# Will this change to a Trainium2 kernel pass its check?

The kernel runs 3 model parts in a row (wan, longf, mobilellm) on the 8 cores of one Trainium2 chip. It is written with Tile and Bass and kept as a source tree under src/, which a build step joins into one file. The check builds it, runs it in the instruction-level simulator with the race detector on, and compares the outputs with a reference. The source before the change passes.

## The change

~~~diff
--- a/src/wan/layer.py
+++ b/src/wan/layer.py
@@ -92,11 +92,12 @@
     k, v, small = keys(ctx), values(ctx, clear_first), after_keys(ctx, res)
     play((k, 1), (small, 1), (k, HEADS + 1), (v, 1), (k, None), (small, 1), (v, None), (queries(ctx), None), (small, None))
     ctx.stream.hold(net, ctx.hello, ctx.arrivals[-1])
-    drain(source_positions(ctx))
+    own = [mod.own_part(ctx, f"w_mod_b.{c}", 7 * c) for c in range(2)]
+    drain(source_positions(ctx), own[0])
     ctx.stream.hold(net, ctx.source_sent, sent=True)
     ctx.vecs["wan"].turn(TURN)
     proj.query_scale(ctx, "q", ctx.q_sums, a["qstat"], a["qstat_in"], a["rq"])
-    own, gate, keep = [mod.own_part(ctx, f"w_mod_b.{c}", 7 * c) for c in range(2)], thirds(ctx), source_norm(ctx)
+    gate, keep, heat = thirds(ctx), source_norm(ctx), warming(ctx, 1, 2, 2, 2)
     for t in ctx.arrivals[:3]:
         net.land(t, nc.tensor)
     k_tiles = [a["k_own"], *ctx.k_in]
@@ -110,7 +111,8 @@
     play((look, 2))
     for t in ctx.arrivals[3:]:
         net.land(t, nc.tensor)
-    for beside in ([(own[0], 1)], [(own[0], 2)], [(own[0], 1)], [], [], [(gate, 1)], [(out[0], 1)], *[[(out[0], 1)]] * 4, [(out[0], 2)], [(out[0], 1), (query[0], 1)]):
+    for beside in ([], [], [], [], [(keep, 1)], [(keep, 1)], [(keep, 1), (out[0], 1)], [(gate, 1), (out[0], 1)], [(keep, None), (out[0], 1)],
+                   [(out[0], 1)], [(out[0], 1), (heat, 1)], [(out[0], 2), (heat, 1)], [(out[0], 1), (heat, 1), (query[0], 1)]):
         play((look, 1), *beside, (look, 1))
     ctx.stream.until("w_cq.1")
     ctx.stream.then(net, "w_o0.2", "w_mod_b.1")
@@ -122,7 +124,7 @@
     norm = [ffn.norm(ctx, xb2[t], h2[t], 4 * t) for t in range(2)]
     up = [ffn.up(ctx, t, h2[t]) for t in range(2)]
     heat = warming(ctx, 7, 2, 2, 2, 5, 9)
-    play((keep, None), (query[0], 2), (out[1], 1), (query[0], 3), (seek[0], 2), (out[1], 1), (seek[0], 2), (out[1], 1), (own[1], 2), (heat, 1),
+    play((query[0], 2), (out[1], 1), (query[0], 3), (seek[0], 2), (out[1], 1), (seek[0], 2), (out[1], 1), (own[1], 2), (heat, 1),
          (seek[0], 1), (out[1], 1), (own[1], 2), (seek[0], 1), (out[1], 1))
     ctx.stream.then(net, "w_o1.2", "w_up.1")
     play((heat, 1), (seek[0], 1), (out[1], 1), (seek[0], 1), (out[1], 1), (seek[0], 1), (out[1], 1))
~~~

## Review

The diff puts own[0], the own_part for w_mod_b.0, into the drain call of source_positions, after it in the argument list, spreads source_norm (keep) over the attention loop, and adds warming(ctx, 1, 2, 2, 2). Read around the hunks in src/wan/layer.py: where do keep, gate, out, look and heat stand relative to the stream holds?

~~~text
$ cat -n src/wan/layer.py | sed -n '76,150p'
76	    mod.bias(ctx, 0)
77	    mod.bias(ctx, 2)
78	    yield
79	    mod.land(ctx, 2, ctx.nc.tensor)
80	    mod.bias(ctx, 1)
81	    yield
82	def source_norm(ctx):
83	    yield from source.finish(ctx, ctx.source_sent)
84	    ctx.net.owe("source")
85	    yield
86	def run(ctx, clear_first, fetch_more, prepare, part_done):
87	    a, net, nc = ctx.arena, ctx.net, ctx.nc
88	    ctx.mods_sent = []
89	    ctx.k_in, ctx.v_in, ctx.sums = [a.next("k_in") for _ in range(3)], [a.next("v_in") for _ in range(3)], {}
90	    res = [a.next("x0h") for _ in range(2)]
91	    begin(ctx, fetch_more)
92	    k, v, small = keys(ctx), values(ctx, clear_first), after_keys(ctx, res)
93	    play((k, 1), (small, 1), (k, HEADS + 1), (v, 1), (k, None), (small, 1), (v, None), (queries(ctx), None), (small, None))
94	    ctx.stream.hold(net, ctx.hello, ctx.arrivals[-1])
95	    drain(source_positions(ctx))
96	    ctx.stream.hold(net, ctx.source_sent, sent=True)
97	    ctx.vecs["wan"].turn(TURN)
98	    proj.query_scale(ctx, "q", ctx.q_sums, a["qstat"], a["qstat_in"], a["rq"])
99	    own, gate, keep = [mod.own_part(ctx, f"w_mod_b.{c}", 7 * c) for c in range(2)], thirds(ctx), source_norm(ctx)
100	    for t in ctx.arrivals[:3]:
101	        net.land(t, nc.tensor)
102	    k_tiles = [a["k_own"], *ctx.k_in]
103	    v_rows = [v[:, t, :] for v in (a["v_own"], *ctx.v_in) for t in range(2)]
104	    mix, xb, cq, stat, stat_in, rc = ([a.next(n) for _ in range(2)] for n in ("mixT", "x1", "cqT", "cstat", "cstat_in", "rc"))
105	    look = attention.attend(ctx, k_tiles, v_rows, mix)
106	    out = [reduce.attention_out(ctx, t, (0, 1), "w_o", mix[t], xb[t], "in_o", half_res=res[t], scale=2, bias_row=0) for t in range(2)]
107	    query = [cross.queries(ctx, t, xb[t], cq[t], stat[t], stat_in[t]) for t in range(2)]
108	    play((look, 4))
109	    warm(ctx, 1, 7)
110	    play((look, 2))
111	    for t in ctx.arrivals[3:]:
112	        net.land(t, nc.tensor)
113	    for beside in ([(own[0], 1)], [(own[0], 2)], [(own[0], 1)], [], [], [(gate, 1)], [(out[0], 1)], *[[(out[0], 1)]] * 4, [(out[0], 2)], [(out[0], 1), (query[0], 1)]):
114	        play((look, 1), *beside, (look, 1))
115	    ctx.stream.until("w_cq.1")
116	    ctx.stream.then(net, "w_o0.2", "w_mod_b.1")
117	    net.retire(nc.tensor, "k_near", "k_far", "k_hop", "v_near", "v_far", "v_hop")
118	    mix2, xb2 = [a.next("mixT") for _ in range(2)], [a.next("x2") for _ in range(2)]
119	    seek = [cross.attend(ctx, t, cq[t], stat[t], stat_in[t], rc[t], mix2[t]) for t in range(2)]
120	    out2 = [reduce.attention_out(ctx, t, (0, 1), "w_co", mix2[t], xb2[t], "in_co", res=xb[t], bias_row=2) for t in range(2)]
121	    h2 = [a.next("h2T") for _ in range(2)]
122	    norm = [ffn.norm(ctx, xb2[t], h2[t], 4 * t) for t in range(2)]
123	    up = [ffn.up(ctx, t, h2[t]) for t in range(2)]
124	    heat = warming(ctx, 7, 2, 2, 2, 5, 9)
125	    play((keep, None), (query[0], 2), (out[1], 1), (query[0], 3), (seek[0], 2), (out[1], 1), (seek[0], 2), (out[1], 1), (own[1], 2), (heat, 1),
126	         (seek[0], 1), (out[1], 1), (own[1], 2), (seek[0], 1), (out[1], 1))
127	    ctx.stream.then(net, "w_o1.2", "w_up.1")
128	    play((heat, 1), (seek[0], 1), (out[1], 1), (seek[0], 1), (out[1], 1), (seek[0], 1), (out[1], 1))
129	    play((out2[0], 1), (query[1], 1), (out2[0], 1), (query[1], 1), (out2[0], 1), (query[1], 1), (out2[0], 1))
130	    ctx.stream.then(net, "w_co0.2", "w_down.0")
131	    play((query[1], 3), (seek[1], 1), (out2[0], 3), (gate, 1), (heat, 1),
132	         (norm[0], 2), (seek[1], 1), (heat, 1), (norm[0], 2), (seek[1], 1), (norm[0], 1), (seek[1], 1), (norm[0], 2), (heat, 1), (up[0], 1), (seek[1], 1))
133	    play((seek[1], 1), (up[0], 1), (seek[1], 1), (up[0], 1), (seek[1], 2), (out2[1], 3), (up[0], 1), (out2[1], 1))
134	    ctx.stream.hold(net, net.open["w_co1.2"])
135	    play((up[0], 1), (out2[1], 3), (norm[1], 2), (up[0], 1), (norm[1], 3), (up[0], None), (norm[1], None))
136	    warm(ctx, 3, 6)
137	    play((up[1], 3), (ffn.halve(ctx, 0, xb2[0]), None), (prepare, 1), (up[1], 1), (ffn.halve(ctx, 1, xb2[1]), None), (prepare, None), (up[1], None))
138	    ctx.stream.until("l_down.1")
139	    down = ffn.down(ctx, part_done)
140	    play((down, 6))
141	    return down
~~~

In src/wan/layer.py, line 113 used to play own[0] four steps in the first three rounds of the attention loop, with gate in the sixth; the change passes own[0] to the drain call (line 95 before the change, 96 after it) and starts keep in the loop. Read the helpers that these lines call, source_positions and thirds: what does each call?

~~~text
$ cat -n src/wan/layer.py | sed -n '1,75p'
1	from src.common.matmul import warm, warming
2	from src.common.order import drain, play
3	from src.wan import attention, cross, ffn, ln1, mod, proj, reduce, source, start
4	from src.wan.config import HEADS, T
5	from src.wan.proj import TURN
6	def begin(ctx, fetch_more):
7	    start.inputs(ctx)
8	    mod.activate(ctx)
9	    ctx.stream.ahead(1)
10	    start.tokens(ctx, 1, ctx.nc.sync)
11	    ctx.stream.ahead(9)
12	    start.source_vectors(ctx)
13	    start.more_vectors(ctx)
14	    fetch_more()
15	    ctx.hello = ctx.net.hello(ctx.arena)
16	    start.vectors(ctx)
17	    ctx.consts.cast()
18	    mod.condition(ctx)
19	    ln1.stats(ctx, 0)
20	    drain(ln1.normalize(ctx, 0), mod.own_part(ctx, "w_mod_a"))
21	    ln1.stats(ctx, 1)
22	    drain(ln1.normalize(ctx, 1))
23	    start.products(ctx)
24	    warm(ctx, 1, 16)
25	    mod.land(ctx, 0, ctx.nc.tensor)
26	    ln1.modulate(ctx)
27	def after_keys(ctx, res):
28	    start.rotary(ctx)
29	    yield
30	    for t in range(2):
31	        ln1.residual(ctx, t, res[t])
32	        yield
33	def keys(ctx):
34	    a, nc, vec = ctx.arena, ctx.nc, ctx.vecs["early"]
35	    sq, sums = a.next("sq"), []
36	    def done(j, xg):
37	        t3 = a.next("t3")
38	        proj.rope(ctx, xg, lambda t1, t2: nc.vector.tensor_add(t3[:], t1[:], t2[:]))
39	        sums.append(t3)
40	    yield from proj.heads(ctx, "w_k", lambda k: a["hT"][:, :, k, :], lambda i: vec.col("g_kn", i), lambda i: a["bg"][:, 6 + i:7 + i],
41	                          lambda i: vec.col("b_k", i), sq, done)
42	    t = proj.post_key_sums(ctx, "kstat", sq, "kstat", "kstat_in")
43	    yield
44	    rk = a.next("rk")
45	    proj.key_scale(ctx, "kstat", t, "kstat", "kstat_in", rk)
46	    wide = rk[:].unsqueeze(1).broadcast_to([128, 2, T])
47	    for j in range(3):
48	        nc.vector.tensor_mul(a["k_own"][:, 2 * j:2 * j + 2, :], sums[j][:], wide)
49	    ctx.k_sent = ctx.net.gather("k", *ctx.k_in, a["k_own"])
50	    yield
51	def values(ctx, clear_first):
52	    a = ctx.arena
53	    yield from proj.values(ctx, "w_v", lambda t, k: a["hT"][:, t, k, :], a["v_own"])
54	    ctx.v_sent = ctx.net.gather("v", *ctx.v_in, a["v_own"])
55	    clear_first(ctx)
56	    ctx.arrivals = [*ctx.net.forward(ctx.k_sent)]
57	    yield
58	def queries(ctx):
59	    a, nc, vec = ctx.arena, ctx.nc, ctx.vecs["early"]
60	    sq = a.next("sq")
61	    def done(j, xg):
62	        proj.rope(ctx, xg, lambda t1, t2: nc.vector.tensor_add(a["qT"][:, 2 * j:2 * j + 2, :], t1[:], t2[:]))
63	    yield from proj.heads(ctx, "w_q", lambda k: a["hT"][:, :, k, :], lambda i: vec.col("g_qn", i), lambda i: a["bg"][:, i:i + 1],
64	                          lambda i: vec.col("b_q", i), sq, done)
65	    ctx.q_sums = proj.row_sums(ctx, TURN, "q", sq, a["qstat"], a["qstat_in"], [slice(0, 128), slice(128, 256)])
66	    ctx.arrivals += ctx.net.forward(ctx.v_sent)
67	    yield
68	def source_positions(ctx):
69	    yield from start.memory(ctx)
70	    start.source_products(ctx)
71	    yield
72	    yield from source.project(ctx)
73	    ctx.source_sent = source.send(ctx)
74	def thirds(ctx):
75	    mod.land(ctx, 1, ctx.nc.tensor)
~~~

source_positions loads memory, multiplies, projects and sets source_sent, and thirds opens with mod.land(ctx, 1, ctx.nc.tensor). The file src/wan/layer.py imports mod from src/wan. Read src/wan/mod.py: which weight slots, PSUM tiles and sends does own_part use, and what does land wait on?

~~~text
$ cat -n src/wan/mod.py | sed -n '1,70p'
1	from src.common.matmul import accumulate
2	from src.common.tables import SILU
3	from src.common.types import ACT, ALU, BF16, F32
4	from src.common.exchange import RANKS, Send
5	from src.wan.config import KT
6	RING = (4, 5, 6, 7)
7	def condition(ctx):
8	    nc, a = ctx.nc, ctx.arena
9	    ps = ctx.banks.take(RING, (128, 12), BF16)
10	    nc.tensor.transpose(ps[:], a["cond_rows"][:], ctx.consts.ident[:12, :12])
11	    nc.vector.tensor_copy(a["condT"][:], ps[:])
12	    ctx.vecs["b_mod"].turn(RING)
13	def activate(ctx):
14	    rows = ctx.arena["cond_rows"]
15	    ctx.tables.use(SILU)
16	    ctx.nc.scalar.activation(rows[:], rows[:], ACT.Silu)
17	def own_part(ctx, slot, bank=0):
18	    nc, a = ctx.nc, ctx.arena
19	    cond, ps, own, rows = a["condT"], ctx.banks.take((bank,), (128, 3), F32), a.next("mod_own"), a.next("mod_rows")
20	    w = ctx.stream.get(slot, shape=(12, 384))
21	    for j in range(3):
22	        accumulate(nc, ps[:, j:j + 1], [(w[:, k, 128 * j:128 * j + 128], cond[:, k:k + 1]) for k in range(KT)])
23	    yield
24	    nc.vector.tensor_copy(own[:], ps[:])
25	    yield
26	    ps = ctx.banks.take((bank,), (3, 128), F32)
27	    nc.tensor.transpose(ps[:], own[:], ctx.consts.exact[:])
28	    yield
29	    nc.vector.tensor_copy(rows[:], ps[:])
30	    dst = a.next("mods_rows")
31	    ctx.mods_sent.append((dst, ctx.net.post(slot, lambda r: [Send(q, dst[3 * r:3 * r + 3, :], rows[:], own=1) for q in range(RANKS)], [dst], [rows])))
32	    yield
33	def land(ctx, third, engine):
34	    nc, a, (rows, t), at, n = ctx.nc, ctx.arena, ctx.mods_sent[third], 24 * third, 3 * RANKS
35	    ctx.net.land(t, engine)
36	    ps = ctx.banks.take((3,), (128, n), F32)
37	    nc.tensor.transpose(ps[:], rows[:], ctx.consts.exact[:n, :n])
38	    nc.vector.tensor_add(a["mods"][:, at:at + n], ps[:], ctx.vecs["b_mod"].col("b_mod", at, n))
39	    if third != 1:
40	        nc.vector.tensor_scalar(a["mod_plus"][:, third // 2, :], mod(ctx, 1 if third == 0 else 4, 0, KT), 1.0, None, op0=ALU.add)
41	    ctx.net.owe(("w_mod_a", "w_mod_b.0", "w_mod_b.1")[third])
42	def bias(ctx, i):
43	    nc, out, vec = ctx.nc, ctx.arena["mod_bias"][:, i, :], ctx.vecs["wan"]
44	    if i == 2:
45	        nc.vector.tensor_scalar(out, vec.col("b_co", 0, KT), 0.5, None, op0=ALU.mult)
46	    else:
47	        gate, b = ((2, "b_o"), (5, "b_down"))[i]
48	        nc.vector.scalar_tensor_tensor(out, mod(ctx, gate, 0, KT), 0.5, vec.col(b, 0, KT), op0=ALU.mult, op1=ALU.mult)
49	def mod(ctx, i, k=0, n=1):
50	    a = 12 * i + k
51	    return ctx.arena["mods"][:, a:a + n]
~~~

In src/wan/mod.py, own_part takes a bank named by the caller (0 for w_mod_b.0), a.next for mod_own, mod_rows and mods_rows, a stream slot, and posts a send; land waits through net.land and calls net.owe. source_norm runs source.finish on ctx.source_sent. Read src/wan/source.py: which banks, arena tiles and stream slots do project, send and finish use?

~~~text
$ cat -n src/wan/source.py | sed -n '1,80p'
1	from src.common.exchange import RANKS, Send
2	from src.common.matmul import accumulate
3	from src.common.norms import rsqrt
4	from src.common.types import ACT, F32
5	from src.wan.config import D, EPS, KT, MEM
6	ACC = (0, 1)
7	COLS = 192
8	def project(ctx):
9	    nc, a, vec = ctx.nc, ctx.arena, ctx.vecs["source"]
10	    mem, ck, cv, sq = a["memT"], a["ck_part"], a["cv_part"], a["ck_sq"]
11	    wk, wv = ctx.stream.get("w_ckv", shape=(12, COLS)), ctx.stream.get("w_ckv", 12 * COLS, shape=(12, COLS))
12	    sizes = (128, 64)
13	    def key_product(j, n):
14	        ps = ctx.banks.take(ACC, (128, MEM), F32)
15	        accumulate(nc, ps[:n], [(wk[:, k, 128 * j:128 * j + n], mem[:, k, :]) for k in range(KT)])
16	        return ps
17	    def keep_keys(j, n, ps):
18	        nc.scalar.activation(ck[:n, j, :], ps[:n], ACT.Identity, bias=a["bg_source"][:n, j:j + 1], scale=a["gg"][:n, j:j + 1])
19	        nc.scalar.activation(sq[:n, j, :], ps[:n], ACT.Square, bias=vec.col("b_ck", j)[:n])
20	    def value_product(t):
21	        ps = ctx.banks.take(ACC, (128, COLS), F32)
22	        accumulate(nc, ps[:], [(mem[:, k, 128 * t:128 * t + 128], wv[:, k, :]) for k in range(KT)])
23	        return ps
24	    ps = key_product(0, 128)
25	    yield
26	    keep_keys(0, 128, ps)
27	    ps = key_product(1, 64)
28	    yield
29	    keep_keys(1, 64, ps)
30	    ps = value_product(0)
31	    yield
32	    nc.scalar.copy(cv[:, 0, :], ps[:])
33	    ps = value_product(1)
34	    yield
35	    nc.scalar.copy(cv[:, 1, :], ps[:])
36	    ps = ctx.banks.take(ACC, (1, MEM), F32)
37	    accumulate(nc, ps[:], [(ctx.consts.ones[:n, 0:1], sq[:n, j, :]) for j, n in enumerate(sizes)])
38	    yield
39	    nc.vector.tensor_copy(a["ck_sum"][:], ps[:])
40	def send(ctx):
41	    a = ctx.arena
42	    ck, cv, sums = a["ck"], a["cv"], a["ck_sums"]
43	    def table(r):
44	        side, block = divmod(r, 4)
45	        out = [Send(q, sums[r:r + 1, :], a["ck_sum"][:], own=1) for q in range(RANKS)]
46	        for g in range(4):
47	            to = 2 * g + side
48	            for j in range(3):
49	                head, half = divmod(3 * block + j, 2)
50	                rows = slice(64 * (j % 2), 64 * (j % 2) + 64)
51	                out.append(Send(to, ck[64 * half:64 * half + 64, head, :], a["ck_part"][rows, j // 2, :], own=8))
52	            out += [Send(to, cv[:, t, COLS * block:COLS * block + COLS], a["cv_part"][:, t, :], own=8) for t in range(2)]
53	        return out
54	    return ctx.net.post("source", table, [ck, cv, sums], [a["ck_part"], a["cv_part"], a["ck_sum"]])
55	def finish(ctx, sent):
56	    nc, a = ctx.nc, ctx.arena
57	    ctx.net.land(sent, nc.vector)
58	    ps = ctx.banks.take((3,), (128, MEM), F32)
59	    nc.tensor.matmul(ps[:], ctx.consts.exact_ones[:RANKS, :], a["ck_sums"][:], start=True, stop=True)
60	    rk = a.next("rk")
61	    rsqrt(ctx, rk[:], ps[:], D, EPS)
62	    yield
63	    for j in range(3):
64	        rows = a["ck"][:, 2 * j:2 * j + 2, :]
65	        nc.vector.tensor_mul(rows, rows, rk[:].unsqueeze(1).broadcast_to([128, 2, MEM]))
66	        yield
~~~

project takes banks 0 and 1 (ACC), own_part for w_mod_b.0 takes bank 0, and finish takes bank 3 and tile rk. Hazards: own_part between source products in bank 0; w_mod_b.0 leaving stream order; mod tiles placed earlier than their region is free; rk, ck and ck_sums overlapping; send order. Where are these tiles, the stream order and the owe labels set?

~~~text
$ grep -rnE 'mod_own|mod_rows|mods_rows|condT|"rk"|ck_sums|ck_part|w_mod_b|w_ckv|def (take|drain|play|next|get|hold|owe|post|warming|ahead|until|then)\b|memT' src
src/wan/layer.py:44:    rk = a.next("rk")
src/wan/layer.py:99:    own, gate, keep = [mod.own_part(ctx, f"w_mod_b.{c}", 7 * c) for c in range(2)], thirds(ctx), source_norm(ctx)
src/wan/layer.py:116:    ctx.stream.then(net, "w_o0.2", "w_mod_b.1")
src/wan/start.py:49:            cols = ctx.arena["memT"][:, 6 * part:6 * part + 6, 128 * t:128 * t + 128]
src/wan/source.py:10:    mem, ck, cv, sq = a["memT"], a["ck_part"], a["cv_part"], a["ck_sq"]
src/wan/source.py:11:    wk, wv = ctx.stream.get("w_ckv", shape=(12, COLS)), ctx.stream.get("w_ckv", 12 * COLS, shape=(12, COLS))
src/wan/source.py:42:    ck, cv, sums = a["ck"], a["cv"], a["ck_sums"]
src/wan/source.py:51:                out.append(Send(to, ck[64 * half:64 * half + 64, head, :], a["ck_part"][rows, j // 2, :], own=8))
src/wan/source.py:54:    return ctx.net.post("source", table, [ck, cv, sums], [a["ck_part"], a["cv_part"], a["ck_sum"]])
src/wan/source.py:59:    nc.tensor.matmul(ps[:], ctx.consts.exact_ones[:RANKS, :], a["ck_sums"][:], start=True, stop=True)
src/wan/source.py:60:    rk = a.next("rk")
src/wan/plan.py:10:        Buf("cond_rows", (12, 128), BF16, s, s), Buf("condT", (128, 12), BF16, s, "w_cross"),
src/wan/plan.py:16:        Buf("mod_own", (128, 3), F32, s, "w_cross", copies=3), Buf("mod_rows", (3, 128), F32, s, "w_cross", copies=3),
src/wan/plan.py:17:        Buf("mods_rows", (24, 128), F32, s, "w_cross", copies=3), Buf("mods", (128, 72), F32, s, "w_down"),
src/wan/plan.py:22:        Buf("memT", (128, KT, MEM), BF16, "w_att", "w_att"),
src/wan/plan.py:23:        Buf("ck_part", (128, 2, MEM), BF16, "w_att", "w_cross"), Buf("cv_part", (128, 2, 192), BF16, "w_att", "w_cross"),
src/wan/plan.py:24:        Buf("ck_sq", (128, 2, MEM), BF16, "w_att", "w_att"), Buf("ck_sum", (1, MEM), F32, "w_att", "w_cross"), Buf("ck_sums", (8, MEM), F32, s, "w_cross"),
src/wan/plan.py:32:        Buf("rk", (128, T), F32, "w_kv", "w_cross", copies=2),
src/wan/plan.py:65:    out.append(Load("w_ckv", ((0, 128, (12, 192)), None, tall(ins["wan_w_ck"], slice(0, 192))),
src/wan/plan.py:67:    mod = [Load(f"w_mod_b.{c}", ((0, 128, (12, 384)), None, tall(ins["wan_w_mod"], bass.ds(rank * 384 + 3072 * (c + 1), 384)))) for c in range(2)]
src/wan/mod.py:11:    nc.vector.tensor_copy(a["condT"][:], ps[:])
src/wan/mod.py:19:    cond, ps, own, rows = a["condT"], ctx.banks.take((bank,), (128, 3), F32), a.next("mod_own"), a.next("mod_rows")
src/wan/mod.py:30:    dst = a.next("mods_rows")
src/wan/mod.py:41:    ctx.net.owe(("w_mod_a", "w_mod_b.0", "w_mod_b.1")[third])
src/common/arena.py:57:    def next(self, name):
src/common/arena.py:65:    def take(self, ring, shape, dtype):
src/common/stream.py:27:    def ahead(self, n=1):
src/common/stream.py:34:    def until(self, name):
src/common/stream.py:37:    def then(self, net, transfer, name):
src/common/stream.py:40:    def hold(self, net, *ts, sent=False):
src/common/stream.py:46:    def get(self, name, off=0, parts=128, shape=None):
src/common/order.py:1:def drain(*stages):
src/common/order.py:8:def play(*steps):
src/common/matmul.py:13:def warming(ctx, bank, *counts):
src/common/exchange.py:51:    def post(self, name, table, dsts, srcs, after=None, line=None):
src/common/exchange.py:81:    def owe(self, name):
~~~

The grep placed memT under w_att, mod_own, mod_rows and mods_rows from s to w_cross with 3 copies, ck_sums from s to w_cross, rk with 2 copies. Take hands out the banks, at line 65 of src/common/arena.py. Read it: what does take do to a bank that a live tile still holds?

~~~text
$ cat -n src/common/arena.py | sed -n '18,76p'
18	        return -(-n * mybir.dt.size(self.dtype) // 32) * 32
19	    @property
20	    def bytes(self):
21	        return self.slot_bytes * self.copies
22	def place(bufs, stages):
23	    at = {s: i for i, s in enumerate(stages)}
24	    span = {b.name: (at[b.first], at[b.last]) for b in bufs}
25	    long = lambda b: 1 + span[b.name][1] - span[b.name][0]
26	    for key in (lambda b: -b.bytes * long(b), lambda b: -b.bytes * long(b) ** 2, lambda b: -b.bytes * long(b) ** 0.5,
27	                lambda b: (-long(b), -b.bytes), lambda b: -b.bytes, lambda b: (span[b.name][0], -b.bytes)):
28	        placed, lost = _lowest(sorted(bufs, key=key), span)
29	        if not lost:
30	            return placed
31	    raise AssertionError(f"SBUF plan: no room for {lost}")
32	def _lowest(bufs, span):
33	    placed = {}
34	    for b in bufs:
35	        lo, hi = span[b.name]
36	        assert lo <= hi, b.name
37	        taken = sorted((placed[o.name], placed[o.name] + o.bytes) for o in bufs
38	                       if o.name in placed and span[o.name][0] <= hi and lo <= span[o.name][1])
39	        off = 0
40	        for a, z in taken:
41	            if off + b.bytes <= a:
42	                break
43	            off = max(off, z)
44	        if off + b.bytes > LIMIT:
45	            return placed, b.name
46	        placed[b.name] = off
47	    return placed, None
48	class Arena:
49	    def __init__(self, pool, bufs, stages):
50	        self.pool, self.bufs = pool, {b.name: b for b in bufs}
51	        assert len(self.bufs) == len(bufs), "two buffers of one name"
52	        self.offsets, self.made, self.turn = place(bufs, stages), {}, {}
53	    def __getitem__(self, name):
54	        if name not in self.made:
55	            self.made[name] = self.next(name)
56	        return self.made[name]
57	    def next(self, name):
58	        b = self.bufs[name]
59	        turn = self.turn[name] = self.turn.get(name, -1) + 1
60	        off = self.offsets[name] + b.slot_bytes * (turn % b.copies)
61	        return self.pool.tile(list(b.shape), b.dtype, name=f"{name}_{turn}", offset=off)
62	class Banks:
63	    def __init__(self, pool):
64	        self.pool, self.turn, self.count = pool, {}, 0
65	    def take(self, ring, shape, dtype):
66	        turn = self.turn[ring] = self.turn.get(ring, -1) + 1
67	        self.count += 1
68	        bank = ring[turn % len(ring)]
69	        return self.pool.tile(list(shape), dtype, name=f"ps{self.count}", offset=bank * BANK)
~~~

take rotates a ring and makes a tile at the bank's offset without itself checking what lies there. memory is called first in source_positions and src/wan/start.py:49 takes a view of memT. Read there: how many steps does memory have, and which ring does it take?

~~~text
$ cat -n src/wan/start.py | sed -n '24,84p'
24	    v = ctx.vecs["early"]
25	    v.turn(RING)
26	    ctx.nc.vector.tensor_mul(ctx.arena["bg"][:, 0:12], v.col("b_q", 0, 12), v.col("g_qn", 0, 12))
27	def source_products(ctx):
28	    nc, a, v = ctx.nc, ctx.arena, ctx.vecs["source"]
29	    v.turn(BESIDE)
30	    nc.vector.tensor_mul(a["gg"][:], v.col("g_ckn", 0, 2), v.col("g_cqn", 0, 2))
31	    nc.vector.tensor_mul(a["bg_source"][:], v.col("b_ck", 0, 2), a["gg"][:])
32	def rotary(ctx):
33	    nc, a = ctx.nc, ctx.arena
34	    rows, twice = a["cs_rows"], a["cs_twice"]
35	    for i in range(2):
36	        dup = twice[:, i].rearrange("p t (e two) -> p t e two", two=2)
37	        nc.gpsimd.tensor_copy(dup, rows[:, i].unsqueeze(3).broadcast_to([128, 2, 64, 2]))
38	    for i in range(2):
39	        out = a[("cosT", "sinT")[i]]
40	        for t in range(2):
41	            rows_to_cols(ctx, RING, twice[:, i, t, :], 1, lambda k0, n, ps: nc.vector.tensor_copy(out[:, 128 * t:128 * t + 128], ps[:, 0, :]))
42	def memory(ctx):
43	    nc, rows, late = ctx.nc, ctx.stream.get("w_mem", shape=(2, 1536)), None
44	    for u in range(5):
45	        if late:
46	            nc.scalar.copy(*late)
47	        if u < 4:
48	            t, part = divmod(u, 2)
49	            cols = ctx.arena["memT"][:, 6 * part:6 * part + 6, 128 * t:128 * t + 128]
50	            late = cols, transposes(ctx, BESIDE, rows[:, t, 768 * part:768 * part + 768], [(128 * k, 128) for k in range(6)])
51	        yield
~~~

memory has 5 steps, takes w_mem from the stream at its first, and transposes into ring BESIDE, whose banks those lines did not show. Read src/common/stream.py: must gets follow the load order, and when is each slot's load issued?

~~~text
$ cat -n src/common/stream.py | sed -n '1,70p'
1	from src.common.arena import Buf
2	from src.common.types import BF16
3	SLOT = 4608
4	SLOTS, MORE = 10, 3
5	def ring_bufs(stages, more_from):
6	    return [Buf("ring", (128, SLOT), BF16, stages[0], stages[-1], copies=SLOTS), Buf("ring_more", (128, SLOT), BF16, more_from, stages[-1], copies=MORE)]
7	class Load:
8	    def __init__(self, name, *parts):
9	        self.name, self.parts = name, parts
10	    def issue(self, tc, slot, sem):
11	        with tc.tile_critical(done={(sem, 16 * len(self.parts)): [slot]}):
12	            for where, cols, src in self.parts:
13	                dst = view(slot, *where)
14	                tc.nc.sync.dma_start(out=dst if cols is None else dst[:, :, cols], in_=src).then_inc(sem, 16)
15	class Stream:
16	    def __init__(self, tc, arena, loads, grow_at):
17	        self.tc, self.arena, self.loads = tc, arena, list(loads)
18	        self.issued, self.slots = 0, {}
19	        self.sems = [tc.alloc_semaphore(f"ring{i}") for i in range(SLOTS + MORE)]
20	        self.order, turn = [], 0
21	        names = [load.name for load in self.loads]
22	        for n in range(len(names)):
23	            at = n - names.index(grow_at)
24	            joined = at >= 0 and at % (SLOTS + MORE) < MORE
25	            self.order.append(SLOTS + at % (SLOTS + MORE) if joined else turn % SLOTS)
26	            turn += not joined
27	    def ahead(self, n=1):
28	        for _ in range(min(n, len(self.loads) - self.issued)):
29	            load, place = self.loads[self.issued], self.order[self.issued]
30	            slot = self.arena.next("ring" if place < SLOTS else "ring_more")
31	            load.issue(self.tc, slot, self.sems[place])
32	            self.issued += 1
33	            self.slots[load.name] = slot
34	    def until(self, name):
35	        while name not in self.slots:
36	            self.ahead()
37	    def then(self, net, transfer, name):
38	        self.hold(net, net.open[transfer])
39	        self.until(name)
40	    def hold(self, net, *ts, sent=False):
41	        here = net.local("held")
42	        with self.tc.tile_critical(done={(here, 1): []}):
43	            for t in ts:
44	                self.tc.nc.sync.wait_ge(*((t.line.sent, t.leave) if sent else (t.line.recv, t.arrive)))
45	            self.tc.nc.sync.nop().then_inc(here, 1)
46	    def get(self, name, off=0, parts=128, shape=None):
47	        self.until(name)
48	        return view(self.slots[name], off, parts, shape)
49	def view(slot, off, parts, shape):
50	    n = 1
51	    for d in shape:
52	        n *= d
53	    assert off + n <= SLOT, (off, shape)
54	    flat = slot[0:parts, off:off + n]
55	    return flat if len(shape) == 1 else flat.rearrange("p (a b) -> p a b", a=shape[0])
56	def tall(src, cols):
57	    return src.rearrange("(k p) n -> p k n", p=128)[:, :, cols]
~~~

A second open point from line 96 of the changed src/wan/layer.py is how drain mixes own[0] with source_positions, since own_part holds bank 0 from its first step to its second. Read src/common/order.py, shown by the grep to hold drain and play: which step follows which?

~~~text
$ cat -n src/common/order.py | sed -n '1,30p'
1	def drain(*stages):
2	    for s in stages:
3	        for _ in s:
4	            pass
5	def chain(*stages):
6	    for s in stages:
7	        yield from s
8	def play(*steps):
9	    for stage, n in steps:
10	        if n is None:
11	            drain(stage)
12	        for _ in range(n or 0):
13	            next(stage, None)
14	def pipeline(n, *steps):
15	    for i in range(n + max(step[0] for step in steps if step)):
16	        for step in steps:
17	            if step is None:
18	                yield
19	            elif 0 <= i - step[0] < n:
20	                step[1](i - step[0])
21	        yield
~~~

get issues each load in list order up to its name, and drain runs its stages one after another, so own[0] begins after source_positions ends and its post now precedes the hold on source_sent (src/wan/layer.py:96 before the change). That hold waits on t.line.sent. Read post and owe in src/common/exchange.py: can increments of w_mod_b.0 meet that count?

~~~text
$ cat -n src/common/exchange.py | sed -n '24,103p'
24	    sent: object
25	    arrived: int = 0
26	    left: int = 0
27	@dataclass
28	class Transfer:
29	    line: Line
30	    arrive: int
31	    leave: int
32	    dsts: list
33	    srcs: list
34	def _mask(full, n):
35	    bits = [b for b in range(16) if full >> b & 1][:n]
36	    return sum(1 << b for b in bits)
37	class Net:
38	    def __init__(self, tc):
39	        self.tc, self.nc, self.open, self.shared = tc, tc.nc, {}, {}
40	        self.lines, self.turn, self.pairs, self.owed = 0, 0, [[], []], []
41	    def _peer(self, arm, rank, send):
42	        p = get_cc_xor_peer_info(arm.logical, rank ^ send.to, node_id_4=arm.node_id_4)
43	        return dict(pid=p.peer_pid, routing_id=p.peer_routing_id, dma_engine_mask=send.mask(p.peer_dma_mask, rank))
44	    def local(self, name):
45	        if name not in self.shared:
46	            self.shared[name] = self.tc.alloc_semaphore("net_" + name)
47	        return self.shared[name]
48	    def line(self, name):
49	        self.lines += 1
50	        return Line(*(self.tc.alloc_semaphore(f"{name}{self.lines}_{end}", fresh=True) for end in ("recv", "sent")))
51	    def post(self, name, table, dsts, srcs, after=None, line=None):
52	        nc = self.nc
53	        sends = {r: table(r) for r in range(RANKS)}
54	        arrive = {r: sum(s.count(q) for q in sends for s in sends[q] if s.to == r) for r in range(RANKS)}
55	        leave = {r: sum(s.count(r) for s in sends[r]) for r in range(RANKS)}
56	        line = line or self.line(name)
57	        all_in, all_out = max(arrive.values()), max(leave.values())
58	        line.arrived, line.left = line.arrived + all_in, line.left + all_out
59	        t = Transfer(line, line.arrived, line.left, dsts, srcs)
60	        posted = self.local("posted")
61	        with self.tc.tile_critical(done={(posted, 1): srcs + dsts}):
62	            if after is not None:
63	                nc.gpsimd.wait_ge(after.line.recv, after.arrive)
64	            for arm in nc.gpsimd.switch_core_id(n=N_ARMS):
65	                r = arm.logical % RANKS
66	                for s in sends[r]:
67	                    nc.gpsimd.remote_dma(s.out, s.src, remote_sem=line.recv, local_sem=line.sent, **self._peer(arm, r, s))
68	                for sem, short in ((line.recv, all_in - arrive[r]), (line.sent, all_out - leave[r])):
69	                    if short:
70	                        nc.gpsimd.sem_inc(sem, short)
71	            nc.gpsimd.nop().then_inc(posted, 1)
72	        self.open[name] = t
73	        return t
74	    def land(self, t, engine):
75	        here = self.local(f"here_{engine.engine.name}")
76	        with self.tc.tile_critical(done={(here, 1): t.dsts}):
77	            engine.wait_ge(t.line.recv, t.arrive)
78	            engine.clobber_nop([engine.lower_ap(d if _is_ap(d) else d[:]) for d in t.dsts])
79	            engine.nop().then_inc(here, 1)
80	        t.dsts = []
81	    def owe(self, name):
82	        self.owed.append(name)
83	    def settle(self, engine):
84	        if self.owed:
85	            self.retire(engine)
86	    def retire(self, engine, *names):
87	        names, self.owed = dict.fromkeys([*self.owed, *names]), []
88	        ts = [self.open.pop(name) for name in names]
89	        srcs, gone = [s for t in ts for s in t.srcs], self.local(f"gone_{engine.engine.name}")
90	        with self.tc.tile_critical(done={(gone, 1): srcs}):
91	            for t in ts:
92	                engine.wait_ge(t.line.sent, t.leave)
93	            engine.clobber_nop([engine.lower_ap(s if _is_ap(s) else s[:]) for s in srcs])
94	            engine.nop().then_inc(gone, 1)
95	    def clear(self, tiles):
96	        cleared = self.local("cleared")
97	        with self.tc.tile_critical(done={(cleared, 1): tiles}):
98	            for t in tiles:
99	                last = self.nc.gpsimd.memset(t[:], 0.0)
100	            last.then_inc(cleared, 1)
101	            self.nc.gpsimd.wait_ge(cleared, 1)
102	    def hello(self, arena):
103	        dst, src = arena.next("hello"), arena.next("hello")
~~~

Every post without a line argument makes a new semaphore pair, and retire pops each owed name once, so those lines show no shared line semaphore for source and w_mod_b.0. Still open: heat in bank 1 beside out[0] with ring (0, 1), and keep in bank 3 beside look. Which banks does each take in src?

~~~text
$ grep -rnE 'take\(|^[A-Z_, ]+ = .*[0-9]|settle\(|BESIDE|def (warm|warming|attend|rsqrt)' src
src/wan/proj.py:5:ACC, TURN = (0, 1, 2, 3), (4, 5, 6, 7)
src/wan/proj.py:11:        ps = ctx.banks.take(ACC, (128, T), F32)
src/wan/proj.py:29:    ps = ctx.banks.take(TURN, (128, 2, T), F32)
src/wan/proj.py:36:    ps = ctx.banks.take(ACC, (128, T), F32)
src/wan/proj.py:48:    ps = ctx.banks.take(ring, (128, len(tokens)), F32)
src/wan/proj.py:64:            ps = ctx.banks.take(ACC, (128, 384), F32)
src/wan/reduce.py:8:        ps = ctx.banks.take(ring, (128, 4, 128), F32)
src/wan/reduce.py:20:    def settle(c, part):
src/wan/cross.py:9:S, TR, AV, ACC = (4, 5, 6), (3,), (2, 7), (0, 1)
src/wan/cross.py:19:            ps = ctx.banks.take(ACC, (128, 2, 128), F32)
src/wan/cross.py:24:    ps = ctx.banks.take(ACC, (128, 1), F32)
src/wan/cross.py:30:def attend(ctx, t, cq, stat, stat_in, rc, mix):
src/wan/cross.py:34:        ps[u], st[u] = ctx.banks.take(S, (128, 2, 256), F32), a.next("st")
src/wan/cross.py:60:            out[g] = ctx.banks.take(AV, (128, 4, 128), F32)
src/wan/config.py:2:D, T, MEM = 1536, 256, 256
src/wan/config.py:3:KT = D // 128
src/wan/config.py:4:HEADS, HD = 6, 128
src/wan/config.py:6:FF, FF_OWN = 4480, 2240
src/wan/config.py:7:UP_TILES = 18
src/wan/config.py:8:EPS = 1e-6
src/wan/config.py:9:SCALE = 0.088388348
src/wan/config.py:10:KEYS = 1024
src/wan/config.py:11:CHUNK = 3
src/wan/output.py:8:            ps = ctx.banks.take((4, 5, 6, 7), (128, 6, 128), BF16)
src/wan/start.py:6:RING, BESIDE = (4, 5, 6, 7), (0, 1)
src/wan/start.py:29:    v.turn(BESIDE)
src/wan/start.py:50:            late = cols, transposes(ctx, BESIDE, rows[:, t, 768 * part:768 * part + 768], [(128 * k, 128) for k in range(6)])
src/wan/source.py:6:ACC = (0, 1)
src/wan/source.py:7:COLS = 192
src/wan/source.py:14:        ps = ctx.banks.take(ACC, (128, MEM), F32)
src/wan/source.py:21:        ps = ctx.banks.take(ACC, (128, COLS), F32)
src/wan/source.py:36:    ps = ctx.banks.take(ACC, (1, MEM), F32)
src/wan/source.py:58:    ps = ctx.banks.take((3,), (128, MEM), F32)
src/wan/plan.py:6:STAGES = ["w_start", "w_mod", "w_kv", "w_q", "w_mem", "w_att", "w_cross", "w_ln2", "w_up", "w_down", "w_out"]
src/wan/mod.py:6:RING = (4, 5, 6, 7)
src/wan/mod.py:9:    ps = ctx.banks.take(RING, (128, 12), BF16)
src/wan/mod.py:19:    cond, ps, own, rows = a["condT"], ctx.banks.take((bank,), (128, 3), F32), a.next("mod_own"), a.next("mod_rows")
src/wan/mod.py:26:    ps = ctx.banks.take((bank,), (3, 128), F32)
src/wan/mod.py:36:    ps = ctx.banks.take((3,), (128, n), F32)
src/wan/attention.py:7:S, TR, AV = (4, 6), (3,), (2,)
(121 lines in all)
~~~

The grep showed attention with S (4, 6), TR (3,) and AV (2,), so heat in bank 1 meets ring (0, 1) of out and query; the shown part did not settle who calls settle. Line 8 of src/wan/reduce.py takes out[0]'s bank: is that tile still read after a yield, where heat's bank 1 may come between?

~~~text
$ cat -n src/wan/reduce.py | sed -n '1,60p'
1	from src.common.matmul import accumulate
2	from src.common.residual import share_and_add
3	from src.common.types import ACT, F32
4	from src.wan.mod import mod
5	def attention_out(ctx, t, ring, weight, mix, xb, recv, half_res=None, res=None, scale=None, bias_row=0):
6	    nc, bias = ctx.nc, ctx.arena["mod_bias"]
7	    def product(c):
8	        ps = ctx.banks.take(ring, (128, 4, 128), F32)
9	        for j in range(4):
10	            m = 4 * c + j
11	            w, at = ctx.stream.get(f"{weight}.{m // 6}", shape=(6, 768)), 128 * (m % 6)
12	            accumulate(nc, ps[:, j, :], [(w[:, i, at:at + 128], mix[:, i, :]) for i in range(6)]
13	                       + ([(ctx.consts.half[:], res[:, m, :])] if res is not None else []))
14	        return ps
15	    def finish(c, part, ps):
16	        for j in range(4):
17	            m = 4 * c + j
18	            nc.scalar.activation(part[:, j, :], ps[:, j, :], ACT.Identity, bias=bias[:, bias_row, m:m + 1],
19	                                 scale=1.0 if scale is None else mod(ctx, scale, m))
20	    def settle(c, part):
21	        nc.vector.tensor_add(part[:], part[:], half_res[:, 4 * c:4 * c + 4, :])
22	    def add(c, part, got):
23	        nc.vector.tensor_add(xb[:, 4 * c:4 * c + 4, :], part[:], got[:])
24	    yield from share_and_add(ctx, f"{weight}{t}", "part", recv, 3, product, finish, add, settle=settle if half_res is not None else None)
~~~

The tile from src/wan/reduce.py:8 is returned by product and read by finish (lines 15-19), and finish also reads mod(ctx, 2, m) and mod_bias; those lines did not show where the yields fall, since share_and_add in src/common/residual.py was not read. Open here are gate's place before finish, and heat in bank 1. Does the check accept the changed kernel?

## Verdict

1. The change runs own[0] after source_positions (drain is sequential, src/common/order.py:1-4), before the hold of line 96; it moves gate two rounds later, spreads keep over the loop and adds heat in bank 1.
2. Banks 0 and 1: each source product is copied out before own[0] starts (src/wan/source.py:26-39), so own[0] overlaps no live tile of source.project.
3. Semaphores: a post without a line makes a new pair (src/common/exchange.py:48-56), so w_mod_b.0 cannot meet the count of source_sent. The owe order stays w_mod_b.0, then source; both are open at line 117.
4. Memory: mod_own, mod_rows and mods_rows have three copies up to w_cross (src/wan/plan.py:16-17); ck_part lives to w_cross too (line 23). The ring spans to the last stage (src/common/stream.py:6), so the hold is likely not a memory guard for source.
5. Bank 3: finish takes it and consumes it in one step (src/wan/source.py:58-61). Whether attention's TR tile in bank 3 is live across a round is open.
6. Weightiest: out[0] starts one round before gate writes mods and mod_bias, which finish reads (src/wan/reduce.py:15-19). Gate precedes the second step of out[0]. If share_and_add makes the first product alone in step one, this is safe; likely so, but unread. Heat starts at the fifth step, when the three products are likely consumed; also open. On balance it passes.

Forecast: passes.

## The check

~~~text
tile_stack_wan_longf_mobilellm.py: 49 modules, 2096 lines
Relative error of output 0 in the simulator: 4.532e-03
Relative error of output 1 in the simulator: 6.809e-03
Relative error of output 2 in the simulator: 7.104e-03
1 passed
~~~

## What the pass rests on

The kernel passed, with relative errors up to 7.104e-03, so the open points did not fire. Line 24 of src/wan/reduce.py hands product, finish and settle to share_and_add, imported from src/common/residual.py. Where is it defined, and at which yields do product and finish run?

~~~text
$ grep -rnE . src/common/residual.py
1:def share_and_add(ctx, name, part_buf, recv_buf, chunks, product, finish, add, lag=3, settle=None):
2:    net, lines, sent, made = ctx.net, ctx.net.pair_lines(chunks), [], []
3:    extra = int(settle is not None)
4:    def send(c):
5:        if settle:
6:            settle(c, made[c])
7:        recv = ctx.arena.next(recv_buf)
8:        sent.append((made[c], recv, net.swap(f"{name}.{c}", recv, made[c], lines[c])))
9:    def join(c):
10:        part, recv, t = sent[c]
11:        net.land(t, ctx.nc.vector)
12:        add(c, part, recv)
13:    ps = None
14:    net.settle(ctx.nc.vector)
15:    for c in range(chunks + 1 + lag + extra):
16:        if extra and 0 <= c - 2 < chunks:
17:            send(c - 2)
18:        if 0 <= c - 1 < chunks:
19:            made.append(ctx.arena.next(part_buf))
20:            finish(c - 1, made[-1], ps)
21:            if not extra:
22:                send(c - 1)
23:        ps = product(c) if c < chunks else None
24:        if c > lag + extra:
25:            join(c - lag - extra - 1)
26:            net.owe(f"{name}.{c - lag - extra - 1}")
27:        yield
~~~

The second open point is bank 1, which heat takes beside out[0]; warming is defined at line 13 of src/common/matmul.py, as an earlier grep showed. Read that file: which tile does warming take, what does it write, and does the tile outlive a yield?

~~~text
$ cat -n src/common/matmul.py | sed -n '1,40p'
1	from src.common.types import F32
2	def accumulate(nc, out, pairs):
3	    pairs = list(pairs)
4	    for i, (lhsT, rhs) in enumerate(pairs):
5	        nc.tensor.matmul(out, lhsT, rhs, start=i == 0, stop=i == len(pairs) - 1)
6	def parts(out, n):
7	    return out.rearrange("p (a b) -> p a b", a=n)
8	def warm(ctx, bank, n):
9	    ones = ctx.consts.ones[:]
10	    ps = ctx.banks.take((bank,), (128, 4, 128), F32)
11	    for _ in range(n):
12	        ctx.nc.tensor.matmul(ps[:], ones, ones.unsqueeze(1).broadcast_to([128, 4, 128]), start=True, stop=True)
13	def warming(ctx, bank, *counts):
14	    for n in counts:
15	        warm(ctx, bank, n)
16	        yield
~~~

warm writes its bank with matmuls and no lines after them read it; finish(0) runs in the second step of out[0], and product(2) is consumed in the fourth, before heat's first. The safety point is then gate before that second step. Which other lines in src write mods or mod_bias, or read them earlier?

~~~text
$ grep -rnE 'mod_bias|"mods"|mod_plus|mod\(ctx|mod\.bias|mod\.land|mod\.mod' src
src/wan/reduce.py:6:    nc, bias = ctx.nc, ctx.arena["mod_bias"]
src/wan/reduce.py:19:                                 scale=1.0 if scale is None else mod(ctx, scale, m))
src/wan/layer.py:25:    mod.land(ctx, 0, ctx.nc.tensor)
src/wan/layer.py:75:    mod.land(ctx, 1, ctx.nc.tensor)
src/wan/layer.py:76:    mod.bias(ctx, 0)
src/wan/layer.py:77:    mod.bias(ctx, 2)
src/wan/layer.py:79:    mod.land(ctx, 2, ctx.nc.tensor)
src/wan/layer.py:80:    mod.bias(ctx, 1)
src/wan/plan.py:17:        Buf("mods_rows", (24, 128), F32, s, "w_cross", copies=3), Buf("mods", (128, 72), F32, s, "w_down"),
src/wan/plan.py:18:        Buf("mod_plus", (128, 2, KT), F32, s, "w_up"), Buf("mod_bias", (128, 3, KT), F32, s, "w_down"),
src/wan/mod.py:38:    nc.vector.tensor_add(a["mods"][:, at:at + n], ps[:], ctx.vecs["b_mod"].col("b_mod", at, n))
src/wan/mod.py:40:        nc.vector.tensor_scalar(a["mod_plus"][:, third // 2, :], mod(ctx, 1 if third == 0 else 4, 0, KT), 1.0, None, op0=ALU.add)
src/wan/mod.py:43:    nc, out, vec = ctx.nc, ctx.arena["mod_bias"][:, i, :], ctx.vecs["wan"]
src/wan/mod.py:48:        nc.vector.scalar_tensor_tensor(out, mod(ctx, gate, 0, KT), 0.5, vec.col(b, 0, KT), op0=ALU.mult, op1=ALU.mult)
src/wan/mod.py:49:def mod(ctx, i, k=0, n=1):
src/wan/mod.py:51:    return ctx.arena["mods"][:, a:a + n]
src/wan/ffn.py:32:            gain, shift = a["mod_plus"][:, 1, k:k + 1], mod(ctx, 3, k)
src/wan/ffn.py:64:    nc, a, hid, out, bias = ctx.nc, ctx.arena, ctx.arena["hid"], ctx.arena["x3T"], ctx.arena["mod_bias"]
src/wan/ffn.py:77:            nc.scalar.activation(_pair(part)[:, j, :], ps[:, j, :], ACT.Identity, bias=bias[:, 1, m:m + 1], scale=mod(ctx, 5, m))
src/wan/ln1.py:21:    nT, h, plus = a["nT"], a["hT"], a["mod_plus"]
src/wan/ln1.py:24:            nc.scalar.activation(h[:, :, k, :], nT[:, :, k, :], ACT.Identity, bias=mod(ctx, 0, k), scale=plus[:, 0, k:k + 1])
src/wan/ln1.py:26:            nc.vector.tensor_scalar(h[:, :, k, :], nT[:, :, k, :], plus[:, 0, k:k + 1], mod(ctx, 0, k), op0=ALU.mult, op1=ALU.add)
~~~

A swap of out[0] and gate in their round would run finish(0) before gate: its activation would then read columns of mods and mod_bias that gate writes. What does the library do with a read of bytes never written, and is it refused at the build or reported in the simulator?

~~~text
$ grep -rnE '[Uu]ninitialized|never written|unwritten|before (it is|being) written' lib/concourse
(library or docs, not printed)
~~~

The grep showed that mods columns 24 to 47 and mod_bias row 0 are written by lines 75 and 76 of src/wan/layer.py, in gate, and src/wan/reduce.py:18-19 reads columns 24 to 35 and that row for out[0]; the library has a check of uninitialized reads in its simulator, on by default. With gate placed after out[0] in its round, does finish(0) read those bytes unwritten?

The change plays out[0] once before gate and once right after it. In share_and_add the first step makes product(0) and no finish, and the second runs finish(0), which reads mods columns 24 to 27 (mod 12 * 2 plus m from 0 to 3) and row 0 of mod_bias. Gate's first step writes both through mod.land and mod.bias. Playing gate after out[0] in that round puts these reads ahead of these writes in program order. The activation should read bytes not yet written through these tiles.

~~~diff
--- a/src/wan/layer.py
+++ b/src/wan/layer.py
@@ -111,7 +111,7 @@
     play((look, 2))
     for t in ctx.arrivals[3:]:
         net.land(t, nc.tensor)
-    for beside in ([], [], [], [], [(keep, 1)], [(keep, 1)], [(keep, 1), (out[0], 1)], [(gate, 1), (out[0], 1)], [(keep, None), (out[0], 1)],
+    for beside in ([], [], [], [], [(keep, 1)], [(keep, 1)], [(keep, 1), (out[0], 1)], [(out[0], 1), (gate, 1)], [(keep, None), (out[0], 1)],
                    [(out[0], 1)], [(out[0], 1), (heat, 1)], [(out[0], 2), (heat, 1)], [(out[0], 1), (heat, 1), (query[0], 1)]):
         play((look, 1), *beside, (look, 1))
     ctx.stream.until("w_cq.1")
~~~

Bad read: the simulator should stop at the Identity activation of src/wan/reduce.py:18, reporting uninitialized bytes, or bytes of another tensor, in mod_bias or mods. Neither a deadlock nor a race report should come first.

~~~text
tile_stack_wan_longf_mobilellm.py: 49 modules, 2096 lines
E   concourse.bass_interp.WorkerFailure: Worker process crashed during simulation: 1 (exit code 1), 2 (exit code 1), 3 (exit code 1), 4 (exit code 1), 5 (exit code 1), 6 (exit code 1), 7 (exit code 1), 8 (exit code 1)
E   Worker 1 raised RuntimeError: Attempt to read data for sbuf tensor mod_bias_0_9731 (id: 157) accessed memory that's uninitialized [len(self.mem_ids) = 424]
E   caused by RuntimeError: in instruction I-9803: OpDebugInfo(OpDebugInfoData { op_name: None, tensorizer_id: None, filename: Some("tile_stack_wan_longf_mobilellm.py"), lineno: Some(1657), bass_funcname: Some("wan_reduce__attention_out.<locals>.finish"), kernel_name: Some("test_tile_stack_wan_longf_mobilellm:timed_kernel"), 
E   (The other workers' errors are in this exception's `raised`, and on stderr.)
1 failed
~~~

## Why

In `src/wan/layer.py` the change plays `out[0]` once before `gate`, yet `gate` still comes before the second step of `out[0]`. In `share_and_add` (`src/common/residual.py`) the first step runs `product(0)` and no finish; the second runs `finish(0)`, which reads `mods` and row 0 of `mod_bias`. `gate`'s first step writes both, through `mod.land` and `mod.bias`. The changed kernel passed; with those two entries swapped in their round, it failed in `finish`, on an uninitialized read of `mod_bias`. The runs do not isolate the earlier `own[0]`, the spread `keep` or `heat` in bank 1, and whether attention's bank 3 tile is live beside `keep` stayed open. In these orders, the kernel held where `gate`'s first step preceded the second step of `out[0]`, and failed where it came just after.

Read before the verdict: src/wan/layer.py:76-150, src/wan/layer.py:1-75, src/wan/mod.py:1-70, src/wan/source.py:1-80, src/common/arena.py:18-76, src/wan/start.py:24-84, src/common/stream.py:1-70, src/common/order.py:1-30, src/common/exchange.py:24-103, src/wan/reduce.py:1-60.
